# Will this change to a Trainium2 kernel pass its check?

The kernel runs 3 model parts in a row (lintf, moonenc, read2) on the 8 cores of one Trainium2 chip. It is written with Tile and Bass and kept as a source tree under src/, which a build step joins into one file. The check builds it, runs it in the instruction-level simulator with the race detector on, and compares the outputs with a reference. The source before the change passes.

## The change

~~~diff
--- a/src/lintf/mix.py
+++ b/src/lintf/mix.py
@@ -4,6 +4,8 @@
 def scores(K, spin):
     pe, L, M = K.pe, K.l, K.lm
     pe.wait_ge(M.dv1, 33)
+    out = banks.half(K.pairs, 4)
+    mm.turn(pe, K.c.ident, [(out[:, c * P : (c + 1) * P], L.kT[:, c * P : (c + 1) * P]) for c in range(5)]).then_inc(M.pe2, 1)
     for b, tiles in ((0, range(4)), (2, range(4, 6))):
         for i in tiles:
             tok = slice(i * P, (i + 1) * P)
@@ -14,20 +16,18 @@
                 m = pe.matmul(out, L.kT[rows, tok], L.qT[rows, tok], start=True, stop=True, skip_group_check=True)
                 if i == tiles[-1]:
                     m.then_inc(M.pe2, 1)
-    out = banks.half(K.pairs, 4)
-    mm.turn(pe, K.c.ident, [(out[:, c * P : (c + 1) * P], L.kT[:, c * P : (c + 1) * P]) for c in range(5)]).then_inc(M.pe2, 1)
-    spin(3)
+    spin(1)
 def masked(K):
     dve, L, M = K.dve, K.l, K.lm
     for n, (h, first, tiles) in enumerate(((0, 0, 4), (1, 0, 4), (0, 4, 2), (1, 4, 2))):
-        dve.wait_ge(M.pe2, n + 1)
+        dve.wait_ge(M.pe2, n + 2)
         src = banks.bank(K.pairs, n)[:, : tiles * P].rearrange("p (i t) -> p i t", t=P)
         mask = K.c.mask[:].unsqueeze(1).to_broadcast([P, tiles, P])
         dve.tensor_tensor(L.A[:, h, first : first + tiles, :], src, mask, OP.mult).then_inc(M.dv2, 1)
 def states(K):
     pe, act, L, M = K.pe, K.act, K.l, K.lm
     act.wait_ge(K.made, 9)
-    act.wait_ge(M.pe2, 5)
+    act.wait_ge(M.pe2, 1)
     act.activation(L.ktok[:].rearrange("p c e -> p (c e)"), banks.half(K.pairs, 4)[:, : 5 * P], AF.Copy).then_inc(M.ac2, 1)
     pe.wait_ge(M.ac2, 1)
     pe.wait_ge(M.dv1, 34)
@@ -55,7 +55,7 @@
             if i:
                 last = mm.chain(pe, out, [(L.qT[:, tok], L.state[:, i - 1, :])], start=False)
         last.then_inc(M.pe2, 1)
-    spin(2)
+    spin(1)
 def divided(K):
     dve, L, M = K.dve, K.l, K.lm
     for g in range(2):
@@ -75,7 +75,7 @@
         pe.wait_ge(M.dv2, 7 + 3 * g)
         out = banks.half(K.pairs, g)
         mm.turn(pe, K.c.ident, [(out[:, n * P : (n + 1) * P], L.mix[:, 3 * g + n, :]) for n in range(3)]).then_inc(M.pe2, 1)
-        spin(2)
+        spin(1)
         act.wait_ge(M.pe2, 10 + g)
         dst = L.mixT[:, :, 3 * g : 3 * g + 3, :].rearrange("p s i r -> p i s r")
         act.activation(dst, out[:, : 3 * P].rearrange("p (i s r) -> p i s r", i=3, r=16), AF.Copy).then_inc(M.ac2, 1)
--- a/src/lintf/program.py
+++ b/src/lintf/program.py
@@ -35,12 +35,12 @@
     project.elu_act(K, 1)
     project.elu_dve(K, 1)
     tables(K)
-    mix.scores(K, lambda count: spin(6, 3))
+    mix.scores(K, lambda count: spin(6, count))
     mix.masked(K)
     mix.states(K)
-    mix.outputs(K, lambda count: spin(5, 3))
+    mix.outputs(K, lambda count: spin(5, count))
     mix.divided(K)
-    mix.turned(K, lambda count: spin(5, 3))
+    mix.turned(K, lambda count: spin(5, count))
     merge.residual(K)
     merge.columns(K)
     spin(5, 6)
--- a/src/read2/readout.py
+++ b/src/read2/readout.py
@@ -60,19 +60,17 @@
     pe.wait_ge(T.ev, g + 1)
     if g:
         pe.wait_ge(T.acc, 2 * g)
-    out = K.pairs[3][:, :, : C.HALF]
-    for v in range(C.TILES):
-        for n in range(2):
-            rhs = R.tab[:, g * C.TILES + v, n * C.HALF : (n + 1) * C.HALF]
-            last = pe.matmul(out[:, n, :], R.pT[:, g % 2, v, :], rhs, start=v == 0, stop=v == C.TILES - 1, skip_group_check=True)
-    last.then_inc(T.va, 1)
-    total, final = R.stat[:, 1:2], g == C.GROUPS - 1
-    dst = R.pack[:].rearrange("p (n c) -> p n c", n=2) if final else R.o[:]
+    out, total, final = K.pairs[3][:, :, : C.HALF], R.stat[:, 1:2], g == C.GROUPS - 1
+    for n in range(2):
+        pairs = [(R.pT[:, g % 2, v, :], R.tab[:, g * C.TILES + v, n * C.HALF : (n + 1) * C.HALF]) for v in range(C.TILES)]
+        last = mm.chain(pe, out[:, n, :], pairs)
+        if n or final:
+            last.then_inc(T.va, 1)
     if g == 0:
         dve.wait_ge(T.ex, 1)
         dve.tensor_copy(total, R.gs[:, 0:1]).then_inc(T.acc, 1)
         dve.wait_ge(T.va, 1)
-        dve.tensor_copy(dst, out).then_inc(T.acc, 1)
+        dve.tensor_copy(R.o[:], out).then_inc(T.acc, 1)
         return
     alpha = R.al[:, g : g + 1]
     dve.wait_ge(T.ex, 2 * g + 1)
@@ -80,8 +78,13 @@
     dve.scalar_tensor_tensor(total, total, alpha, R.gs[:, g : g + 1], OP.mult, OP.add).then_inc(T.acc, 1)
     if final:
         dve.tensor_copy(R.stat[:, 0:1], R.nm[:, g : g + 1]).then_inc(T.acc, 1)
+        pack = R.pack[:].rearrange("p (n c) -> p n c", n=2)
+        for n in range(2):
+            dve.wait_ge(T.va, g + 1 + n)
+            dve.scalar_tensor_tensor(pack[:, n], R.o[:, n], alpha, out[:, n], OP.mult, OP.add).then_inc(T.acc, 1)
+        return
     dve.wait_ge(T.va, g + 1)
-    dve.scalar_tensor_tensor(dst, R.o[:], alpha, out, OP.mult, OP.add).then_inc(T.acc, 1)
+    dve.scalar_tensor_tensor(R.o[:], R.o[:], alpha, out, OP.mult, OP.add).then_inc(T.acc, 1)
 def run(K):
     rows(K)
     for g in range(2):
@@ -102,6 +105,6 @@
     pool, R, T = K.pool, K.r, K.rm
     pool.wait_ge(T.acc, 2 * C.GROUPS)
     exchange.scatter(pool, R.stA[:], R.stat[:], T.land_st, T.sent, "R (S r) c -> S r R c", r=C.OWN)
-    pool.wait_ge(T.acc, 2 * C.GROUPS + 1)
+    pool.wait_ge(T.acc, 2 * C.GROUPS + 2)
     exchange.scatter(pool, R.pkA[:], R.pack[:], T.land_pk, T.sent, "R (S r) c -> S (R r) c", r=C.OWN)
 
~~~

## Review

The change moves the transposes ahead of the score products in mix.py, shortens the spins and splits the last readout step. This read is to find out which tiles, banks and semaphore counts src/lintf/mix.py uses.

~~~text
$ cat -n src/lintf/mix.py | sed -n '1,80p'
1	from src.common import banks, exchange, mm
2	from src.common.names import AF, OP, P
3	from src.lintf import config as C
4	def scores(K, spin):
5	    pe, L, M = K.pe, K.l, K.lm
6	    pe.wait_ge(M.dv1, 33)
7	    for b, tiles in ((0, range(4)), (2, range(4, 6))):
8	        for i in tiles:
9	            tok = slice(i * P, (i + 1) * P)
10	            at = (i - tiles[0]) * P
11	            for h in range(2):
12	                rows = slice(64 * h, 64 * h + 64)
13	                out = banks.bank(K.pairs, b + h)[:, at : at + P]
14	                m = pe.matmul(out, L.kT[rows, tok], L.qT[rows, tok], start=True, stop=True, skip_group_check=True)
15	                if i == tiles[-1]:
16	                    m.then_inc(M.pe2, 1)
17	    out = banks.half(K.pairs, 4)
18	    mm.turn(pe, K.c.ident, [(out[:, c * P : (c + 1) * P], L.kT[:, c * P : (c + 1) * P]) for c in range(5)]).then_inc(M.pe2, 1)
19	    spin(3)
20	def masked(K):
21	    dve, L, M = K.dve, K.l, K.lm
22	    for n, (h, first, tiles) in enumerate(((0, 0, 4), (1, 0, 4), (0, 4, 2), (1, 4, 2))):
23	        dve.wait_ge(M.pe2, n + 1)
24	        src = banks.bank(K.pairs, n)[:, : tiles * P].rearrange("p (i t) -> p i t", t=P)
25	        mask = K.c.mask[:].unsqueeze(1).to_broadcast([P, tiles, P])
26	        dve.tensor_tensor(L.A[:, h, first : first + tiles, :], src, mask, OP.mult).then_inc(M.dv2, 1)
27	def states(K):
28	    pe, act, L, M = K.pe, K.act, K.l, K.lm
29	    act.wait_ge(K.made, 9)
30	    act.wait_ge(M.pe2, 5)
31	    act.activation(L.ktok[:].rearrange("p c e -> p (c e)"), banks.half(K.pairs, 4)[:, : 5 * P], AF.Copy).then_inc(M.ac2, 1)
32	    pe.wait_ge(M.ac2, 1)
33	    pe.wait_ge(M.dv1, 34)
34	    for n, (bank, slots) in enumerate(((5, range(3)), (6, range(3, 5)))):
35	        for s in slots:
36	            out = banks.bank(K.pairs, bank)[:, (s - slots[0]) * 130 : (s - slots[0] + 1) * 130]
37	            last = mm.chain(pe, out, [(L.ktok[:, c, :], L.va[:, c].rearrange("p h e -> p (h e)")) for c in range(s + 1)])
38	        last.then_inc(M.pe2, 1)
39	        act.wait_ge(M.pe2, 6 + n)
40	        src = banks.bank(K.pairs, bank)[:, : len(slots) * 130].rearrange("p (s e) -> p s e", e=130)
41	        for h in range(2):
42	            rows, cols = slice(64 * h, 64 * h + 64), slice(65 * h, 65 * h + 65)
43	            act.activation(L.state[rows, slots[0] : slots[-1] + 1, cols], src[rows, :, cols], AF.Copy).then_inc(M.ac2, 1)
44	def outputs(K, spin):
45	    pe, L, M = K.pe, K.l, K.lm
46	    for g in range(2):
47	        pe.wait_ge(M.dv2, 2 + 2 * g)
48	        for i in range(3 * g, 3 * g + 3):
49	            tok = slice(i * P, (i + 1) * P)
50	            out = banks.bank(K.pairs, 7 if g == 0 else 4)[:, (i % 3) * 130 : (i % 3 + 1) * 130]
51	            if i in (1, 4):
52	                pe.wait_ge(M.ac2, 3 if i == 1 else 5)
53	            for h in range(2):
54	                last = mm.chain(pe, out[:, 65 * h : 65 * h + 65], [(L.A[:, h, i, :], L.va[:, i, h, :])], start=h == 0, stop=i == 0)
55	            if i:
56	                last = mm.chain(pe, out, [(L.qT[:, tok], L.state[:, i - 1, :])], start=False)
57	        last.then_inc(M.pe2, 1)
58	    spin(2)
59	def divided(K):
60	    dve, L, M = K.dve, K.l, K.lm
61	    for g in range(2):
62	        dve.wait_ge(M.pe2, 8 + g)
63	        tiles = slice(3 * g, 3 * g + 3)
64	        out = banks.bank(K.pairs, 7 if g == 0 else 4)[:, :390].rearrange("p (i h e) -> p i h e", i=3, h=2)
65	        den = L.den[:, tiles, :]
66	        dve.tensor_scalar(den, out[:, :, :, 64], 1e-6, None, OP.add).then_inc(M.dv2, 1)
67	        dve.wait_ge(M.dv2, 5 + 3 * g)
68	        dve.reciprocal(den, den).then_inc(M.dv2, 1)
69	        dve.wait_ge(M.dv2, 6 + 3 * g)
70	        mix = L.mix[:, tiles, :].rearrange("p i (h e) -> p i h e", h=2)
71	        dve.tensor_tensor(mix, out[:, :, :, 0:64], den.unsqueeze(3).to_broadcast([P, 3, 2, 64]), OP.mult).then_inc(M.dv2, 1)
72	def turned(K, spin):
73	    pe, act, pool, L, M = K.pe, K.act, K.pool, K.l, K.lm
74	    for g in range(2):
75	        pe.wait_ge(M.dv2, 7 + 3 * g)
76	        out = banks.half(K.pairs, g)
77	        mm.turn(pe, K.c.ident, [(out[:, n * P : (n + 1) * P], L.mix[:, 3 * g + n, :]) for n in range(3)]).then_inc(M.pe2, 1)
78	        spin(2)
79	        act.wait_ge(M.pe2, 10 + g)
80	        dst = L.mixT[:, :, 3 * g : 3 * g + 3, :].rearrange("p s i r -> p i s r")
~~~

The change splits the last readout step into two halves with one increment of T.va each. This read is to find out who waits on T.va and T.acc in src/read2/readout.py and at which counts.

~~~text
$ cat -n src/read2/readout.py | sed -n '1,80p'
1	from src.common import banks, exchange, mm, softmax
2	from src.common.names import AF, OP, P
3	from src.read2 import config as C
4	def rows(K):
5	    pe, act, dve, R, T = K.pe, K.act, K.dve, K.r, K.rm
6	    pe.wait_ge(T.land_h2, 16)
7	    a, b = (banks.half(K.pairs, n) for n in (2, 3))
8	    x = R.h2A
9	    mm.turn(pe, K.c.ident, [(a[:, n * P : (n + 1) * P], x[:, n * P : (n + 1) * P]) for n in range(2)]).then_inc(T.pe, 1)
10	    last = [(b[64 * n : 64 * n + 64, 256:384], x[:, 512:]) for n in range(2)]
11	    mm.turn(pe, K.c.ident, [(b[:, n * P : (n + 1) * P], x[:, (n + 2) * P : (n + 3) * P]) for n in range(2)] + last).then_inc(T.pe, 1)
12	    dve.wait_ge(T.pe, 9)
13	    dve.tensor_copy(R.h2T[:, 0:2, :].rearrange("p b t -> p (b t)"), a[:, :256]).then_inc(T.dv, 1)
14	    act.wait_ge(T.pe, 10)
15	    act.activation(R.h2T[:, 2:5, :].rearrange("p b t -> p (b t)"), b[:, :384], AF.Copy).then_inc(T.ac, 1)
16	def scores(K, g):
17	    pe, R, T = K.pe, K.r, K.rm
18	    if g == 0:
19	        pe.wait_ge(T.dv, 16)
20	        pe.wait_ge(T.ac, 4)
21	    if g >= 2:
22	        pe.wait_ge(T.ex, 1 if g == 2 else 2 * (g - 2))
23	    out = [K.pairs[g % 2][:, n, :] for n in range(2)]
24	    for n in range(2):
25	        mm.chain(pe, out[n], [(R.h2T[:, b, :], R.tabT[:, C.SLOT[g], b, n * 512 : (n + 1) * 512]) for b in range(4)], stop=False)
26	    for n in range(2):
27	        half = slice(64 * n, 64 * n + 64)
28	        last = mm.chain(pe, out[n], [(R.h2T[half, 4, :], R.tab4[half, g, :])], start=False)
29	    last.then_inc(T.sc, 1)
30	def running_max(K, g):
31	    dve, R, T = K.dve, K.r, K.rm
32	    dve.wait_ge(T.sc, g + 1)
33	    out = R.nm if g == 0 else R.raw
34	    softmax.minus_max(dve, out[:, g : g + 1], K.pairs[g % 2][:]).then_inc(T.mx, 1)
35	    if g:
36	        dve.wait_ge(T.mx, 2 * g)
37	        dve.tensor_tensor(R.nm[:, g : g + 1], R.raw[:, g : g + 1], R.nm[:, g - 1 : g], OP.min).then_inc(T.mx, 1)
38	def weights(K, g):
39	    act, R, T = K.act, K.r, K.rm
40	    act.wait_ge(T.mx, 2 * g + 1)
41	    if g >= 2:
42	        act.wait_ge(T.tn, g - 1)
43	    pr = R.pr[:, g % 2, :].rearrange("p (n k) -> p n k", n=2)
44	    softmax.exps(act, pr, K.pairs[g % 2][:], R.nm[:, g : g + 1], R.gs[:, g : g + 1]).then_inc(T.ex, 1)
45	    if g:
46	        act.activation(R.al[:, g : g + 1], R.nm[:, g - 1 : g], AF.Exp, scale=-1.0, bias=R.nm[:, g : g + 1]).then_inc(T.ex, 1)
47	def turned(K, g):
48	    pe, act, R, T = K.pe, K.act, K.r, K.rm
49	    pe.wait_ge(T.ex, 1 if g == 0 else 2 * g)
50	    if g >= 2:
51	        pe.wait_ge(T.ev, g - 1)
52	    out = banks.half(K.pairs, 4 + g % 2)
53	    mm.turn(pe, K.c.ident, [(out[:, v * P : (v + 1) * P], R.pr[:, g % 2, v * P : (v + 1) * P]) for v in range(C.TILES)]).then_inc(T.tn, 1)
54	    act.wait_ge(T.tn, g + 1)
55	    if g >= 2:
56	        act.wait_ge(T.va, g - 1)
57	    act.activation(R.pT[:, g % 2].rearrange("p v t -> p (v t)"), out, AF.Copy).then_inc(T.ev, 1)
58	def values(K, g):
59	    pe, dve, R, T = K.pe, K.dve, K.r, K.rm
60	    pe.wait_ge(T.ev, g + 1)
61	    if g:
62	        pe.wait_ge(T.acc, 2 * g)
63	    out = K.pairs[3][:, :, : C.HALF]
64	    for v in range(C.TILES):
65	        for n in range(2):
66	            rhs = R.tab[:, g * C.TILES + v, n * C.HALF : (n + 1) * C.HALF]
67	            last = pe.matmul(out[:, n, :], R.pT[:, g % 2, v, :], rhs, start=v == 0, stop=v == C.TILES - 1, skip_group_check=True)
68	    last.then_inc(T.va, 1)
69	    total, final = R.stat[:, 1:2], g == C.GROUPS - 1
70	    dst = R.pack[:].rearrange("p (n c) -> p n c", n=2) if final else R.o[:]
71	    if g == 0:
72	        dve.wait_ge(T.ex, 1)
73	        dve.tensor_copy(total, R.gs[:, 0:1]).then_inc(T.acc, 1)
74	        dve.wait_ge(T.va, 1)
75	        dve.tensor_copy(dst, out).then_inc(T.acc, 1)
76	        return
77	    alpha = R.al[:, g : g + 1]
78	    dve.wait_ge(T.ex, 2 * g + 1)
79	    dve.wait_ge(T.acc, 2 * g)
80	    dve.scalar_tensor_tensor(total, total, alpha, R.gs[:, g : g + 1], OP.mult, OP.add).then_inc(T.acc, 1)
~~~

The change passes count to spin in src/lintf/program.py. This read is to find out what spin does, which memory it writes, and what runs before and after the mix calls.

~~~text
$ cat -n src/lintf/program.py | sed -n '1,70p'
1	from src.common import banks, exchange, warm
2	from src.common.names import AF
3	from src.lintf import merge, mix, mlp, norm1, project
4	from src.moonenc import program as moonenc
5	from src.moonenc.project import tables
6	from src.read2 import fill
7	from src.read2.config import WINDOWS
8	def start(K):
9	    K.c.make(K.pool, K.made)
10	    K.pool.memset(K.l.va[:], 1.0).then_inc(K.made, 1)
11	    K.pool.memset(K.l.state[:], 0.0).then_inc(K.made, 1)
12	    exchange.credit(K.pool, K.lm.ready, K.lm.out_ready)
13	    K.c.picker(K.nc, K.made)
14	    K.pe.wait_ge(K.made, 3)
15	def run(K):
16	    def spin(bank, count):
17	        warm.spin(K.pe, K.c.ident, banks.bank(K.pairs, bank), count)
18	    start(K)
19	    spin(4, 9)
20	    norm1.columns(K)
21	    spin(4, 4)
22	    norm1.rows(K)
23	    for i in range(3):
24	        norm1.turns(K, [i])
25	        spin(7, 3)
26	    norm1.out_act(K, 0, range(8))
27	    project.sums(K, 0)
28	    project.elu_act(K, 0)
29	    norm1.turns(K, range(3, 6))
30	    spin(7, 3)
31	    norm1.out_act(K, 1, range(4))
32	    norm1.out_dve(K, 1, range(4, 8))
33	    project.elu_dve(K, 0)
34	    project.sums(K, 1)
35	    project.elu_act(K, 1)
36	    project.elu_dve(K, 1)
37	    tables(K)
38	    mix.scores(K, lambda count: spin(6, 3))
39	    mix.masked(K)
40	    mix.states(K)
41	    mix.outputs(K, lambda count: spin(5, 3))
42	    mix.divided(K)
43	    mix.turned(K, lambda count: spin(5, 3))
44	    merge.residual(K)
45	    merge.columns(K)
46	    spin(5, 6)
47	    merge.sums(K)
48	    spin(5, 10)
49	    merge.normed(K)
50	    merge.turned(K)
51	    merge.spread(K)
52	    moonenc.prepare(K)
53	    K.act.preload_act_table(AF.Gelu_apprx_tanh)
54	    spin(4, 16)
55	    mlp.up(K, 0)
56	    mlp.up(K, 1)
57	    for i in (0, 1):
58	        mlp.down(K, i)
59	    mlp.send(K, 0)
60	    mlp.up(K, 2)
61	    mlp.up(K, 3)
62	    for i in (2, 3):
63	        mlp.down(K, i)
64	    mlp.send(K, 1)
65	    for i in (4, 5):
66	        mlp.down(K, i)
67	        mlp.send(K, i - 2)
68	    K.act.preload_act_table(AF.Exp)
69	    mlp.bias(K)
70	    mlp.total(K, 0)
~~~

The spin function in program.py lines 16 to 17 writes a chosen bank, and mix.py line 17 uses half 4 after a wait on M.dv1 at 33. Hazards to test: half 4 still read when the earlier transposes write it, dv1 or pe2 counts, banks 0 to 3. Which banks does project use, and with which increments?

~~~text
$ cat -n src/lintf/project.py | sed -n '1,80p'
1	from src.common import banks
2	from src.common.names import AF, OP, P
3	from src.common.stream import RING
4	from src.lintf import config as C
5	from src.order import N
6	BANKS = ((4, 5, 6), (7, 4, 5))
7	def wait_block(K, g, j):
8	    if g == 0:
9	        K.pe.wait_ge(K.lm.ac1, 4 + j)
10	    elif j < 4:
11	        K.pe.wait_ge(K.lm.ac1, 16 + j)
12	    else:
13	        K.pe.wait_ge(K.lm.dv1, 21 + j)
14	def sums(K, g):
15	    pe, L, M = K.pe, K.l, K.lm
16	    q, k, v = (banks.bank(K.pairs, b)[:, : C.HALF] for b in BANKS[g])
17	    at = slice(g * C.HALF, (g + 1) * C.HALF)
18	    row = slice(C.ROW_QK, C.ROW_QK + 1)
19	    ones = K.c.ones[row, :].unsqueeze(1).to_broadcast([1, 3, P])
20	    if g == 0:
21	        for n in ("b_q", "b_k", "wq", "wk", "wv"):
22	            pe.wait_ge(K.ring[N["l." + n] % RING], 16 * (N["l." + n] // RING + 1))
23	    order = range(C.KB) if g == 0 else (4, 0, 5, 1, 6, 2, 7, 3)
24	    steps = [(j, s) for j in order for s in "qkv"] if g == 0 else [(j, s) for w in ("qk", "v") for j in order for s in w]
25	    for j, s in steps:
26	        start, stop = j == order[0], j == order[-1]
27	        if g == 1 and start and s != "q":
28	            pe.wait_ge(M.dv1, 29 if s == "k" else 30)
29	        if start and s != "v":
30	            out, at_row = (q, 0) if s == "q" else (k, P)
31	            pe.matmul(out.rearrange("p (i t) -> p i t", i=3), K.c.rows[row, at_row : at_row + P], ones, start=True, stop=False)
32	        if s == "q":
33	            wait_block(K, g, j)
34	            last = pe.matmul(q, L.wq[:, j, :], L.hT[:, j, at], start=False, stop=stop)
35	        elif s == "k":
36	            last = pe.matmul(k, L.wk[:, j, :], L.hT[:, j, at], start=False, stop=stop)
37	        else:
38	            for i in range(3):
39	                tok = slice(g * C.HALF + i * P, g * C.HALF + (i + 1) * P)
40	                last = pe.matmul(v[:, i * P : (i + 1) * P], L.hT[:, j, tok], L.wv[:, j, :], start=start and i == 0, stop=stop, skip_group_check=True)
41	        if stop:
42	            last.then_inc(M.pe1, 1)
43	def elu_act(K, g):
44	    act, L, M = K.act, K.l, K.lm
45	    for n in range(2):
46	        act.wait_ge(M.pe1, 4 + n if g == 0 else 10 + n)
47	        if g == 1:
48	            act.wait_ge(M.dv1, 29 + n)
49	        src = banks.bank(K.pairs, BANKS[g][n])[:, : C.HALF]
50	        act.activation(L.e[:, n, :], src, AF.Relu, scale=-1.0).then_inc(M.ac1, 1)
51	    for n in range(2):
52	        act.wait_ge(M.ac1, 12 + 8 * g + n)
53	        act.activation(L.e[:, n, :], L.e[:, n, :], AF.Exp, scale=-1.0).then_inc(M.ac1, 1)
54	def elu_dve(K, g):
55	    dve, L, M, c = K.dve, K.l, K.lm, K.c
56	    at = slice(g * C.HALF, (g + 1) * C.HALF)
57	    for n, out in enumerate((L.qT, L.kT)):
58	        dve.wait_ge(M.ac1, 14 + 8 * g + n)
59	        src = banks.bank(K.pairs, BANKS[g][n])[:, : C.HALF]
60	        dve.scalar_tensor_tensor(out[:, at], src, 1.0, L.e[:, n, :], OP.add, OP.max).then_inc(M.dv1, 1)
61	    dve.wait_ge(M.pe1, 6 if g == 0 else 12)
62	    dve.wait_ge(K.made, 9)
63	    if g == 0:
64	        dve.wait_ge(K.ring[N["l.b_v"] % RING], 16 * (N["l.b_v"] // RING + 1))
65	    src = banks.bank(K.pairs, BANKS[g][2])[:, : C.HALF].rearrange("p (i h e) -> p i h e", i=3, h=2)
66	    for h in range(2):
67	        bias = c.bv[:, 64 * h : 64 * h + 64].unsqueeze(1).to_broadcast([P, 3, 64])
68	        last = dve.tensor_tensor(L.va[:, 3 * g : 3 * g + 3, h, 0:64], src[:, :, h, :], bias, OP.add)
69	    last.then_inc(M.dv1, 1)
~~~

Line 17 of mix.py takes half 4 through banks.half, and rows of readout.py takes halves 2 and 3. This grep is to find out how banks.bank and banks.half are defined in src/common.

~~~text
$ grep -rnE . src/common/banks.py
1:from src.common.names import BF, F32, P
2:def place(nc):
3:    return [nc.alloc_psum_tensor(f"pair{k}", [P, 2, 512], F32) for k in range(4)]
4:def bank(pairs, k):
5:    return pairs[k // 2][:, k % 2, :]
6:def half(pairs, k):
7:    return pairs[k // 2][:, k % 2, :].bitcast(BF)
~~~

The final branch of values in readout.py lies past line 80, and turned of readout.py line 56 waits on T.va at g - 1. This read is to find out what follows in run, the waits on T.acc and T.va, and who sends R.stat and R.pack.

~~~text
$ cat -n src/read2/readout.py | sed -n '78,120p'
78	    dve.wait_ge(T.ex, 2 * g + 1)
79	    dve.wait_ge(T.acc, 2 * g)
80	    dve.scalar_tensor_tensor(total, total, alpha, R.gs[:, g : g + 1], OP.mult, OP.add).then_inc(T.acc, 1)
81	    if final:
82	        dve.tensor_copy(R.stat[:, 0:1], R.nm[:, g : g + 1]).then_inc(T.acc, 1)
83	    dve.wait_ge(T.va, g + 1)
84	    dve.scalar_tensor_tensor(dst, R.o[:], alpha, out, OP.mult, OP.add).then_inc(T.acc, 1)
85	def run(K):
86	    rows(K)
87	    for g in range(2):
88	        scores(K, g)
89	        running_max(K, g)
90	    weights(K, 0)
91	    turned(K, 0)
92	    for g in range(C.GROUPS):
93	        if g + 2 < C.GROUPS:
94	            scores(K, g + 2)
95	            running_max(K, g + 2)
96	        if g + 1 < C.GROUPS:
97	            weights(K, g + 1)
98	            turned(K, g + 1)
99	        values(K, g)
100	    send(K)
101	def send(K):
102	    pool, R, T = K.pool, K.r, K.rm
103	    pool.wait_ge(T.acc, 2 * C.GROUPS)
104	    exchange.scatter(pool, R.stA[:], R.stat[:], T.land_st, T.sent, "R (S r) c -> S r R c", r=C.OWN)
105	    pool.wait_ge(T.acc, 2 * C.GROUPS + 1)
106	    exchange.scatter(pool, R.pkA[:], R.pack[:], T.land_pk, T.sent, "R (S r) c -> S (R r) c", r=C.OWN)
~~~

In project.py, M.dv1 at 33 comes from the second kT write, which reads bank 4. Open hazards: ktok written at pe2 1 while scores still read kT and qT, and pack half 0 written while pT and tab are still read. Where do these tiles lie?

~~~text
$ grep -rnE 'ktok|kT\b|"pack"|"pT"|\bpack\b|"tab"|qT\b|"o"' src
src/moonenc/mlp.py:23:    mm.chain(pe, acc, [(M.mT[:, b, :], M.w["o"][:, b, :]) for b in range(C.KB)]).then_inc(T.peC, 1)
src/moonenc/plan.py:20:        self.qT = z.put("qT", [P, 768], BF)
src/moonenc/plan.py:21:        self.kT = z.put("kT", [P, 768], BF)
src/moonenc/plan.py:25:        self.pT = z.put("pT", [P, 2, 6, P], BF)
src/moonenc/attend.py:13:    act.activation(M.kT[:52, 384:], k1[:, :384], AF.Copy).then_inc(T.acB, 1)
src/moonenc/attend.py:14:    for n, (dst, src) in enumerate(((M.kT[:52, :384], k0[:, :384]), (M.qT[:52, :P], q0[:, :P]), (M.qT[:52, P:], q1[:, : 5 * P]))):
src/moonenc/attend.py:29:        last = pe.matmul(out, M.qT[:, i * P : (i + 1) * P], M.kT[:, n * 384 : (n + 1) * 384], start=True, stop=True)
src/moonenc/program.py:10:    for n, t in enumerate((K.m.qT, K.m.kT)):
src/read2/readout.py:70:    dst = R.pack[:].rearrange("p (n c) -> p n c", n=2) if final else R.o[:]
src/read2/readout.py:106:    exchange.scatter(pool, R.pkA[:], R.pack[:], T.land_pk, T.sent, "R (S r) c -> S (R r) c", r=C.OWN)
src/read2/plan.py:5:    READOUT = ("stA", "pkA", "finA", "h2T", "pr", "pT", "o", "pack", "raw", "nm", "al", "gs", "stat", "cf", "cs", "small", "wide", "mixer", "fin")
src/read2/plan.py:15:        self.tab = Zone(nc, "table", "r").put("tab", [P, GROUPS * TILES, D], BF)
src/read2/plan.py:33:        self.pT = z.put("pT", [P, 2, TILES, P], BF)
src/read2/plan.py:34:        self.o = z.put("o", [P, 2, D // 2], F32)
src/read2/plan.py:35:        self.pack = z.put("pack", [P, D], BF)
src/lintf/mix.py:14:                m = pe.matmul(out, L.kT[rows, tok], L.qT[rows, tok], start=True, stop=True, skip_group_check=True)
src/lintf/mix.py:18:    mm.turn(pe, K.c.ident, [(out[:, c * P : (c + 1) * P], L.kT[:, c * P : (c + 1) * P]) for c in range(5)]).then_inc(M.pe2, 1)
src/lintf/mix.py:31:    act.activation(L.ktok[:].rearrange("p c e -> p (c e)"), banks.half(K.pairs, 4)[:, : 5 * P], AF.Copy).then_inc(M.ac2, 1)
src/lintf/mix.py:37:            last = mm.chain(pe, out, [(L.ktok[:, c, :], L.va[:, c].rearrange("p h e -> p (h e)")) for c in range(s + 1)])
src/lintf/mix.py:56:                last = mm.chain(pe, out, [(L.qT[:, tok], L.state[:, i - 1, :])], start=False)
src/lintf/project.py:57:    for n, out in enumerate((L.qT, L.kT)):
src/lintf/plan.py:21:        self.qT = z.put("qT", [P, 768], BF)
src/lintf/plan.py:22:        self.kT = z.put("kT", [P, 768], BF)
src/lintf/plan.py:26:        self.ktok = z.put("ktok", [P, 5, P], BF)
~~~

The grep pointed to src/read2/plan.py for pT, o, pack and tab. This read is to find out where R.pack, R.pT, R.tab, R.o, R.al and R.stat lie in memory and which tiles share bytes.

~~~text
$ cat -n src/read2/plan.py | sed -n '1,75p'
1	from src.common.arena import ZONES, Zone
2	from src.common.names import BF, F32, P
3	from src.read2.config import D, GROUPS, HID, KB, KP, OWN, TILES
4	class Plan:
5	    READOUT = ("stA", "pkA", "finA", "h2T", "pr", "pT", "o", "pack", "raw", "nm", "al", "gs", "stat", "cf", "cs", "small", "wide", "mixer", "fin")
6	    def __init__(self, nc, y):
7	        z = Zone(nc, "read", "r")
8	        self.gu = z.put("gu", [KP, KB, 2 * HID], BF)
9	        self.wd = z.put("wd", [KP, 2, D], BF)
10	        self.gain = z.put("gain", [OWN, 2, D], BF)
11	        self.h1A = z.put("h1A", [P, D], BF)
12	        self.ptA = z.put("ptA", [P, D], BF)
13	        self.h2A = z.put("h2A", [P, D], BF)
14	        self.stA = z.put("stA", [OWN, 8, 2], F32)
15	        self.tab = Zone(nc, "table", "r").put("tab", [P, GROUPS * TILES, D], BF)
16	        span = sum(ZONES[n][1] for n in ("mlp", "qkv", "x", "norm"))
17	        self.tabT = Zone(nc, "mlp", "r", span=span).put("tabT", [P, GROUPS, 4, 1024], BF)
18	        z = Zone(nc, "wo", "r")
19	        self.tab4 = z.put("tab4", [P, GROUPS, 512], BF)
20	        self.pkA = z.put("pkA", [P, D], BF)
21	        self.finA = z.put("finA", [P, D], BF)
22	        self.y = y[:OWN]
23	        z = Zone(nc, "turnw", "r")
24	        self.h1 = z.put("h1", [OWN, D], BF)
25	        self.hT = z.put("hT", [KP, KB, P], BF)
26	        self.th = z.put("th", [P, HID], F32)
27	        self.hid = z.put("hid", [P, HID], BF)
28	        self.hidT = z.put("hidT", [KP, 2, P], BF)
29	        self.part = z.put("part", [P, D], BF)
30	        self.h2 = z.put("h2", [OWN, D], BF)
31	        self.h2T = z.put("h2T", [P, 5, P], BF)
32	        self.pr = z.put("pr", [P, 2, 1024], BF)
33	        self.pT = z.put("pT", [P, 2, TILES, P], BF)
34	        self.o = z.put("o", [P, 2, D // 2], F32)
35	        self.pack = z.put("pack", [P, D], BF)
36	        self.st = z.put("st", [OWN, 2, 6], F32)
37	        self.mv = z.put("mv", [OWN, 2], F32)
38	        self.ms = z.put("ms", [OWN, 1], F32)
39	        self.rstd = z.put("rstd", [OWN, 1], F32)
40	        self.raw = z.put("raw", [P, 8], F32)
41	        self.nm = z.put("nm", [P, 8], F32)
42	        self.al = z.put("al", [P, 8], F32)
43	        self.gs = z.put("gs", [P, 8], F32)
44	        self.stat = z.put("stat", [P, 2], F32)
45	        self.cf = z.put("cf", [OWN, 8], F32)
46	        self.cs = z.put("cs", [OWN, 8], F32)
47	        self.small = z.put("small", [OWN, 8], F32)
48	        self.wide = z.put("wide", [OWN, 8, OWN], BF)
49	        self.mixer = z.put("mixer", [P, OWN], BF)
50	        self.fin = z.put("fin", [OWN, D], BF)
51	NAMES = ("pe", "ac", "dv", "po", "fp", "fd", "fa", "sc", "mx", "ex", "tn", "ev", "va", "acc", "peC", "acC", "dvC", "sent")
52	LANDS = ("h1", "pt", "h2", "st", "pk", "fin", "y0", "y1")
53	class Marks:
54	    def __init__(self, tc):
55	        for n in NAMES:
56	            setattr(self, n, tc.alloc_semaphore("r_" + n))
57	        for n in LANDS:
58	            setattr(self, "land_" + n, tc.alloc_semaphore("r_land_" + n, fresh=True))
~~~

In read2/plan.py lines 31 to 35 list pT, o and pack as separate puts of zone turnw. This read is to find out how lintf/plan.py places kT, ktok, A and state and names its semaphores.

~~~text
$ cat -n src/lintf/plan.py | sed -n '1,80p'
1	from src.common.arena import Zone
2	from src.common.names import BF, F32, P
3	class Plan:
4	    def __init__(self, nc):
5	        def zone(name):
6	            return Zone(nc, name, "l")
7	        self.x = zone("x").put("x", [P, 6, 1024], BF)
8	        self.xh = zone("hid").put("xh", [P, 3, 1024], BF)
9	        self.hT = zone("norm").put("hT", [P, 8, 768], BF)
10	        z = zone("qkv")
11	        self.wq, self.wk, self.wv = (z.put(n, [P, 8, P], BF) for n in ("wq", "wk", "wv"))
12	        self.wo = zone("wo").put("wo", [P, 8, 1024], BF)
13	        z = zone("mlp")
14	        self.wd = z.put("wd", [P, 4, 1024], BF)
15	        self.wu = z.put("wu", [P, 8, 512], BF)
16	        self.h2A = zone("x").put("h2A", [P, 6144], BF)
17	        self.got = zone("norm").put("got", [P, 6, 1024], BF)
18	        self.hid = zone("hid").put("hid", [P, 4, 768], BF)
19	        self.part = zone("wo").put("part", [P, 6, 1024], BF)
20	        z = zone("keep")
21	        self.qT = z.put("qT", [P, 768], BF)
22	        self.kT = z.put("kT", [P, 768], BF)
23	        self.e = z.put("e", [P, 2, 384], F32)
24	        self.xh2 = z.put("xh2", [96, 1024], BF, at=3072)
25	        z.at = 6144
26	        self.ktok = z.put("ktok", [P, 5, P], BF)
27	        self.va = z.put("va", [P, 6, 2, 65], BF)
28	        self.A = z.put("A", [P, 2, 6, P], BF)
29	        self.state = z.put("state", [P, 5, 130], BF)
30	        self.mix = z.put("mix", [P, 6, P], BF)
31	        self.mixT = z.put("mixT", [P, 8, 6, 16], BF)
32	        self.mixA = z.put("mixA", [P, 8, 96], BF)
33	        self.xo = z.put("xo", [96, 1024], BF)
34	        self.h2 = z.put("h2", [P, 6, 8, 16], BF)
35	        z.at = 21696
36	        self.x2 = z.put("x2", [96, 1024], F32)
37	        self.y = z.put("y", [96, 1024], BF)
38	        self.st = z.put("st", [P, 2, 2, 6], F32)
39	        self.mv = z.put("mv", [P, 6, 2], F32)
40	        self.rstd = z.put("rstd", [P, 6], F32)
41	        self.nmr = z.put("nmr", [P, 3], F32)
42	        self.den = z.put("den", [P, 6, 2], F32)
43	NAMES = ("pe1", "ac1", "dv1", "po1", "pe2", "ac2", "dv2", "pe3", "ac3", "dv3", "po3", "up", "hid", "dn", "pd", "pa", "sm", "bp", "bd", "ba", "bs", "y", "ready", "out_ready", "out_mix", "out_h", "out_p", "out_b")
44	LANDS = ("mix", "h0", "h1", "h2", "h3", "p0", "p1", "p2", "p3", "b0", "b1")
45	class Marks:
46	    def __init__(self, tc):
47	        for n in NAMES:
48	            setattr(self, n, tc.alloc_semaphore("l_" + n, fresh=n == "ready"))
49	        for n in LANDS:
50	            setattr(self, "land_" + n, tc.alloc_semaphore("l_land_" + n, fresh=True))
~~~

In lintf/plan.py, lines 20 to 26, ktok starts at 6144, after qT, kT and e (1536 + 1536 + 3072), so it shares no byte with them. Which files besides mix.py name pe2 or ac2?

~~~text
$ grep -rnE '\b(pe2|ac2)\b' src
src/lintf/mix.py:16:                    m.then_inc(M.pe2, 1)
src/lintf/mix.py:18:    mm.turn(pe, K.c.ident, [(out[:, c * P : (c + 1) * P], L.kT[:, c * P : (c + 1) * P]) for c in range(5)]).then_inc(M.pe2, 1)
src/lintf/mix.py:23:        dve.wait_ge(M.pe2, n + 1)
src/lintf/mix.py:30:    act.wait_ge(M.pe2, 5)
src/lintf/mix.py:31:    act.activation(L.ktok[:].rearrange("p c e -> p (c e)"), banks.half(K.pairs, 4)[:, : 5 * P], AF.Copy).then_inc(M.ac2, 1)
src/lintf/mix.py:32:    pe.wait_ge(M.ac2, 1)
src/lintf/mix.py:38:        last.then_inc(M.pe2, 1)
src/lintf/mix.py:39:        act.wait_ge(M.pe2, 6 + n)
src/lintf/mix.py:43:            act.activation(L.state[rows, slots[0] : slots[-1] + 1, cols], src[rows, :, cols], AF.Copy).then_inc(M.ac2, 1)
src/lintf/mix.py:52:                pe.wait_ge(M.ac2, 3 if i == 1 else 5)
src/lintf/mix.py:57:        last.then_inc(M.pe2, 1)
src/lintf/mix.py:62:        dve.wait_ge(M.pe2, 8 + g)
src/lintf/mix.py:77:        mm.turn(pe, K.c.ident, [(out[:, n * P : (n + 1) * P], L.mix[:, 3 * g + n, :]) for n in range(3)]).then_inc(M.pe2, 1)
src/lintf/mix.py:79:        act.wait_ge(M.pe2, 10 + g)
src/lintf/mix.py:81:        act.activation(dst, out[:, : 3 * P].rearrange("p (i s r) -> p i s r", i=3, r=16), AF.Copy).then_inc(M.ac2, 1)
src/lintf/mix.py:83:    pool.wait_ge(M.ac2, 7)
src/lintf/merge.py:9:    pe.wait_ge(K.lm.ac2, 7)
src/lintf/plan.py:43:NAMES = ("pe1", "ac1", "dv1", "po1", "pe2", "ac2", "dv2", "pe3", "ac3", "dv3", "po3", "up", "hid", "dn", "pd", "pa", "sm", "bp", "bd", "ba", "bs", "y", "ready", "out_ready", "out_mix", "out_h", "out_p", "out_b")
~~~

The bank 4 closure rests on M.dv1 reaching 33 exactly at the second kT write. This read is to find out how many increments of M.dv1 norm1.py makes before elu_dve, and from which engine.

~~~text
$ cat -n src/lintf/norm1.py | sed -n '1,75p'
1	from src.common import banks, mm, norm, vectors
2	from src.common.names import AF, OP
3	from src.common.stream import RING
4	from src.lintf import config as C
5	from src.order import N
6	def columns(K):
7	    pe, act, c = K.pe, K.act, K.c
8	    for n in ("g_a", "b_a", "g_m", "b_m"):
9	        pe.wait_ge(K.ring[N["l." + n] % RING], 16 * (N["l." + n] // RING + 1))
10	    psum = banks.half(K.pairs, 3)
11	    vectors.turn(pe, c, psum, C.VEC, 4, C.D, 8).then_inc(K.vec, 1)
12	    act.wait_ge(K.vec, 1)
13	    vectors.out(act, c.cols[:, :32], psum, 4, 8).then_inc(K.vec, 1)
14	def stats(K, i):
15	    dve, L, M, n = K.dve, K.l, K.lm, N[f"l.x{i}"]
16	    dve.wait_ge(K.ring[n % RING], 16 * (n // RING + 1))
17	    norm.moments(dve, L.st[:, i % 2], L.x[:, i, :], C.D).then_inc(M.dv1, 1)
18	def rows(K):
19	    dve, pool, act, L, M = K.dve, K.pool, K.act, K.l, K.lm
20	    stats(K, 0)
21	    for i in range(C.TILES):
22	        mv, mean, var, rstd = L.mv[:, i], L.mv[:, i, 0:1], L.mv[:, i, 1:2], L.rstd[:, i : i + 1]
23	        dve.wait_ge(M.dv1, max(4 * i, 1))
24	        dve.bn_aggr(mv, L.st[:, i % 2]).then_inc(M.dv1, 1)
25	        dve.wait_ge(M.dv1, 4 * i + 2)
26	        dve.tensor_scalar(var, var, C.EPS, None, OP.add).then_inc(M.dv1, 1)
27	        pool.wait_ge(M.dv1, 4 * i + 3)
28	        norm.inverse(pool, rstd, var, K.c.half[:]).then_inc(M.po1, 1)
29	        if i < 5:
30	            stats(K, i + 1)
31	        dve.wait_ge(M.po1, i + 1)
32	        if i < 3:
33	            norm.minus(dve, L.nmr[:, i : i + 1], mean, rstd).then_inc(M.dv1, 1)
34	            act.wait_ge(M.dv1, 4 * i + 5)
35	            norm.center_act(act, L.xh[:, i, :], L.x[:, i, :], L.nmr[:, i : i + 1], rstd).then_inc(M.ac1, 1)
36	        else:
37	            dve.wait_ge(M.pe1, i - 2)
38	            norm.center(dve, L.xh[:, i % 3, :], L.x[:, i, :], mean, rstd).then_inc(M.dv1, 1)
39	def turns(K, tiles):
40	    pe, L, M = K.pe, K.l, K.lm
41	    for i in tiles:
42	        if i < 3:
43	            pe.wait_ge(M.ac1, i + 1)
44	        else:
45	            pe.wait_ge(M.dv1, min(4 * i + 5, 24))
46	        x = L.xh[:, i % 3, :].rearrange("p (c j) -> p j c", j=8)
47	        for b in range(4):
48	            if i == 3:
49	                pe.wait_ge(M.ac1, 2 * b + 5)
50	            out = banks.half(K.pairs, b)[:, :768].rearrange("p (j i c) -> p j i c", j=2, i=3)
51	            last = mm.turn(pe, K.c.ident, [(out[:, j, i % 3, :], x[:, 2 * b + j, :]) for j in range(2)])
52	        last.then_inc(M.pe1, 1)
53	def block(K, g, j):
54	    c = K.c.cols
55	    src = banks.half(K.pairs, j // 2)[:, (j % 2) * C.HALF : (j % 2 + 1) * C.HALF]
56	    return K.l.hT[:, j, g * C.HALF : (g + 1) * C.HALF], src, c[:, C.G_A[j] : C.G_A[j] + 1], c[:, C.B_A[j] : C.B_A[j] + 1]
57	def out_act(K, g, blocks):
58	    act, M = K.act, K.lm
59	    act.wait_ge(K.vec, 2)
60	    act.wait_ge(M.pe1, 3 if g == 0 else 9)
61	    for j in blocks:
62	        dst, src, gain, bias = block(K, g, j)
63	        act.activation(dst, src, AF.Identity, scale=gain, bias=bias).then_inc(M.ac1, 1)
64	def out_dve(K, g, blocks):
65	    dve, M = K.dve, K.lm
66	    dve.wait_ge(K.vec, 2)
67	    dve.wait_ge(M.pe1, 9)
68	    for j in blocks:
69	        dst, src, gain, bias = block(K, g, j)
70	        dve.tensor_scalar(dst, src, gain, bias, OP.mult, OP.add).then_inc(M.dv1, 1)
~~~

Every M.dv1 increment in norm1.py comes from dve, 24 by rows and 4 by out_dve, so 33 is the second kT write. In pairs[3] the middle index picks the bank (banks.py line 5), and each readout half takes C.HALF columns there. This grep is to find out the sizes in read2/config.py.

~~~text
$ grep -rnE . src/read2/config.py
1:D, WIDE, EXTRA, HID, OWN, EPS = 576, 416, 160, 192, 16, 1e-6
2:KB, KP = 6, 96
3:GROUPS, TILES = 6, 8
4:HALF = 288
5:SLOT = (1, 2, 3, 0, 4, 5)
6:_WINDOWS = (
7:    ((5, "act"), (6, "dve"), (5, "act"), (6, "dve")),
8:    ((5, "act"), (7, "act"), (6, "act")), ((5, "act"), (7, "dve"), (6, "dve"), (5, "act"), (7, "dve")), ((5, "act"), (7, "act"), (6, "act")),
9:    ((5, "act"), (7, "act"), (6, "act"), (4, "dve"), (5, "act"), (7, "dve"), (6, "act"), (4, "dve"), (5, "dve"), (7, "act")),
10:    ((6, "act"), (7, "dve")), ((6, "act"), (7, "dve"), (6, "dve")),
11:)
12:FILL = sum(_WINDOWS, ())
13:_ENDS = [sum(map(len, _WINDOWS[: n + 1])) for n in range(len(_WINDOWS))]
14:WINDOWS = [range(end - len(w), end) for w, end in zip(_WINDOWS, _ENDS)]
~~~

D is 576, HALF 288 and GROUPS 6, so each half of pairs[3] lies in its own bank. src/read2/program.py and src/read2/fill.py were not read. Does the changed kernel pass the check?

## Verdict

1. The change moves the kT transposes ahead of the score products, shortens spins, and splits the final readout by halves.
2. Bank 4: g=1 keys lie there (project.py 6). Its DVE reader raises dv1 to 33 (norm1.py 24 + 4, then elu_dve's fifth), after ACT's exponentials. PE still waits for 33.
3. M.pe2: transposes give 1, score banks 2 to 5. masked waits n + 2, states 1; later counts are unchanged. The full pe2 grep shows PE increments in mix.py alone.
4. ACT may now write ktok while scores read kT and qT. Offsets in keep: qT 0, kT 1536, e 3072, ktok 6144 (lintf/plan.py 20 to 26), so nothing is shared.
5. Spins write banks 6 and 5; bank 5 follows ac2 waits 3 and 5 (mix.py 52).
6. Final step: the earlier groups give T.va 5, the halves 6 and 7, matching g + 1 + n. DVE reads bank 6 while PE writes bank 7. pT, o and pack are separate puts (read2/plan.py 33 to 35), tab another zone.
7. T.acc: statistics reach 12, pack halves 13 and 14; send waits 12, then 14.
8. Weightiest was step 4, closed by offsets. Open but likely harmless: read2/program.py and fill.py unread.

Forecast: passes.

## The check

~~~text
tile_stack_lintf_moonenc_read2.py: 41 modules, 1662 lines
Relative error of output 0 in the simulator: 3.094e-03
Relative error of output 1 in the simulator: 3.558e-03
Relative error of output 2 in the simulator: 8.988e-03
1 passed
~~~

## What the pass rests on

The check passed: 1 passed, with relative errors 3.094e-03, 3.558e-03 and 8.988e-03 for outputs 0 to 2. The shift of the M.pe2 counts in masked of mix.py is a guard that the moved transposes need. Does the kernel fail when that wait alone returns to n + 1?

The transposes now raise M.pe2 to 1, and the last product of each score bank raises it to 2, 3, 4 and 5. The wait at n + 2 in masked keeps the DVE multiply from reading bank n before PE has finished writing it. With n + 1, the multiply of bank 0 is released by the transposes alone, and each later bank by the bank before it. No wait then orders the last PE writes of a bank before the DVE read, so the race detector should likely report the pair.

~~~diff
--- a/src/lintf/mix.py
+++ b/src/lintf/mix.py
@@ -20,7 +20,7 @@
 def masked(K):
     dve, L, M = K.dve, K.l, K.lm
     for n, (h, first, tiles) in enumerate(((0, 0, 4), (1, 0, 4), (0, 4, 2), (1, 4, 2))):
-        dve.wait_ge(M.pe2, n + 2)
+        dve.wait_ge(M.pe2, n + 1)
         src = banks.bank(K.pairs, n)[:, : tiles * P].rearrange("p (i t) -> p i t", t=P)
         mask = K.c.mask[:].unsqueeze(1).to_broadcast([P, tiles, P])
         dve.tensor_tensor(L.A[:, h, first : first + tiles, :], src, mask, OP.mult).then_inc(M.dv2, 1)
~~~

Data race: the build succeeds and the run likely stops with RaceCondition between a PE matmul write and the DVE tensor_tensor read of the same score bank, most likely pair0, from masked and scores in mix.py.

~~~text
tile_stack_lintf_moonenc_read2.py: 41 modules, 1662 lines
E   concourse.bass_interp.WorkerRaceCondition: Worker process crashed during simulation: 1 (exit code 1), 2 (exit code 1), 3 (exit code 1), 4 (exit code 1), 5 (exit code 1), 6 (exit code 1), 7 (exit code 1), 8 (exit code 1)
E   Worker 1 raised bass_rust.PsumBankConflict: PSUM bank conflict (core 0): DVE READ(pair0) and the earlier PE WRITE(pair0) both use PSUM bank 0, partitions 0-31, and nothing orders them: the earlier instruction is PE instruction #177 and engine DVE is only synchronized with PE instructions through #170. Two engines may not access one 2048-byte PSUM bank within the same 32-partition quadrant at the same time, reads included and whether or not their bytes overlap (here partitions 0-127 on PE and 0-127 on DVE): the bank is one single-ported RAM per partition and the hardware does not arbitrate. On trn2 the NEFF runs to completion and NRT reports TRAINIUM_NC_ERROR_TYPE_PSUM_COLLISION (NRT_EXEC_COMPLETED_WITH_ERR, code 1004), a colliding read can return corrupted data and a colliding Activation or DVE write is mostly dropped; measured for every pairing of a PE write, an Activation read or write and a DVE read or write in one block, clean across quadrants and across banks. Order the two with a semaphore wait, or put them on different banks. (neuron-cc's scheduler fences such pairs, in a 
E   Prior Instruction I-690 :  PE Matmult out=[dt.float32@pair0_set+384:[[1024, 128], [1, 128]]] in=[dt.bfloat16@timed_kernel/l_qT_118_set+384:[[768, 64], [1, 128]], dt.bfloat16@timed_kernel/l_kT_119_set+384:[[768, 64], [1, 128]]] start_tensor_calc=True stop_tensor_calc=True tile_size=(64, 128) tile_position=(0, 0)  update:S[l_pe2]++1 layer=timed_kernel
E   Current Instruction I-698 : DVE TensorTensor wait:S[l_pe2]>=1 out=[dt.bfloat16@timed_kernel/l_A_124_set:[[1536, 128], [1, 512]]] in=[dt.float32@pair0_set:[[1024, 128], [1, 512]], dt.bfloat16@timed_kernel/c_mask_95_set:[[128, 128], [0, 4], [1, 128]]] op=AluOpType.mult  update:S[l_dv2]++1 layer=timed_kernel
E   Prior WRITE AP: PhysicalAccessPattern(ap=[[1024, 128], [1, 128]], offset=384, dtype=dt.float32, dynamic_ap_info=None, memref='pair0', memsetref='pair0_set', shape_register=None, bass_ap=None)
E   Current READ AP: PhysicalAccessPattern(ap=[[1024, 128], [1, 512]], offset=0, dtype=dt.float32, dynamic_ap_info=None, memref='pair0', memsetref='pair0_set', shape_register=None, bass_ap=None)
E   Prior Instruction Traceback:
E     File "test_sim_stack_lintf_moonenc_read2.py", line 1161, in test_tile_stack_lintf_moonenc_read2
E       _rtest()
E     File "test_sim_stack_lintf_moonenc_read2.py", line 867, in test_tile_stack_lintf_moonenc_read2
E       _ret = tile_stack_lintf_moonenc_read2_kernel(tc, ins, outs)
E     File "src/main.py:12, in tile_stack_lintf_moonenc_read2_kernel
E       schedule__run(tc, ins, outs)
E     File "src/schedule.py:61, in schedule__run
E       lintf_program__run(K)
E     File "src/lintf/program.py:38, in lintf_program__run
E       lintf_mix__scores(K, lambda count: spin(6, count))
E     File "src/lintf/mix.py:16, in lintf_mix__scores
E       m = pe.matmul(out, L.kT[rows, tok], L.qT[rows, tok], start=True, stop=True, skip_group_check=True)
E   Current Instruction Traceback:
E     File "test_sim_stack_lintf_moonenc_read2.py", line 1161, in test_tile_stack_lintf_moonenc_read2
E       _rtest()
E     File "test_sim_stack_lintf_moonenc_read2.py", line 867, in test_tile_stack_lintf_moonenc_read2
E       _ret = tile_stack_lintf_moonenc_read2_kernel(tc, ins, outs)
E     File "src/main.py:12, in tile_stack_lintf_moonenc_read2_kernel
E       schedule__run(tc, ins, outs)
E     File "src/schedule.py:61, in schedule__run
E       lintf_program__run(K)
E     File "src/lintf/program.py:39, in lintf_program__run
E       lintf_mix__masked(K)
E     File "src/lintf/mix.py:26, in lintf_mix__masked
E       dve.tensor_tensor(L.A[:, h, first : first + tiles, :], src, mask, common_names__OP.mult).then_inc(M.dv2, 1)
E   (The other workers' errors are in this exception's `raised`, and on stderr.)
1 failed
~~~

## Why

In src/lintf/mix.py the moved kT transposes raise M.pe2 to 1, and the last products of score banks 0 to 3 raise it to 2 to 5. The waits at n + 2 in masked follow that shift, and the kernel passed. With n + 1 restored, DVE's read of pair0 waited for M.pe2 at 1 and was unordered with the PE matmul write that raises M.pe2 next. The try forecast RaceCondition; the message names PsumBankConflict, on the forecast pair. The runs do not isolate the ktok placement, the earlier ACT wait, the shorter spins or the readout's T.va and T.acc counts. In masked, the reads of the score banks held where each wait's count was the one reached by that bank's last product; with every count one lower, the run failed at bank 0.

Read before the verdict: src/lintf/mix.py:1-80, src/read2/readout.py:1-80, src/lintf/program.py:1-70, src/lintf/project.py:1-80, src/read2/readout.py:78-120, src/read2/plan.py:1-75, src/lintf/plan.py:1-80, src/lintf/norm1.py:1-75.
